# Will this change to a Trainium2 kernel pass its check?

The kernel runs 3 model parts in a row (tinystar, lstm, stablelm) on the 8 cores of one Trainium2 chip. It is written with Tile and Bass and kept as a source tree under src/, which a build step joins into one file. The check builds it, runs it in the instruction-level simulator with the race detector on, and compares the outputs with a reference. The source before the change passes.

## The change

~~~diff
--- a/src/common/norm.py
+++ b/src/common/norm.py
@@ -1,15 +1,21 @@
 from src.common.types import ALU, F32, P
 STATS, MOMENTS = 6, 2
-def normalize(core, out, x, width, eps, tag, chunk=384):
-    arena, nc = core.arena, core.nc
-    n = width // chunk
-    stats = arena.tile("small", [P, n, STATS], F32, at=0, name=f"{tag}_stats")
-    for i in range(n):
-        nc.vector.bn_stats(stats[:, i, :], x[:, i * chunk : (i + 1) * chunk])
-    moments = arena.tile("small", [P, MOMENTS], F32, at=128, name=f"{tag}_moments")
-    nc.vector.bn_aggr(moments[:], stats[:])
-    rstd = arena.tile("small", [P, 1], F32, at=160, name=f"{tag}_rstd")
-    nc.gpsimd.tensor_scalar(rstd[:], moments[:, 1:2], eps, None, ALU.add)
-    nc.gpsimd.tensor_tensor(rstd[:], rstd[:], core.half[:], ALU.pow)
-    nc.vector.tensor_scalar(out, x, moments[:, 0:1], rstd[:], ALU.subtract, ALU.mult)
+class Stats:
+    def __init__(self, core, x, width, tag, chunk=384):
+        self.core, self.x, self.chunk, self.tag, self.taken = core, x, chunk, tag, 0
+        self.tile = core.arena.tile("small", [P, width // chunk, STATS], F32, at=0, name=f"{tag}_stats")
+    def take(self):
+        i = self.taken
+        self.core.nc.vector.bn_stats(self.tile[:, i, :], self.x[:, i * self.chunk : (i + 1) * self.chunk])
+        self.taken += 1
+    def normalize(self, out, eps):
+        core, nc, arena = self.core, self.core.nc, self.core.arena
+        while self.taken < self.tile.shape[1]:
+            self.take()
+        moments = arena.tile("small", [P, MOMENTS], F32, at=128, name=f"{self.tag}_moments")
+        nc.vector.bn_aggr(moments[:], self.tile[:])
+        rstd = arena.tile("small", [P, 1], F32, at=160, name=f"{self.tag}_rstd")
+        nc.gpsimd.tensor_scalar(rstd[:], moments[:, 1:2], eps, None, ALU.add)
+        nc.gpsimd.tensor_tensor(rstd[:], rstd[:], core.half[:], ALU.pow)
+        nc.vector.tensor_scalar(out, self.x, moments[:, 0:1], rstd[:], ALU.subtract, ALU.mult)
 
--- a/src/common/vectors.py
+++ b/src/common/vectors.py
@@ -14,7 +14,7 @@
         view = self.rows[:].rearrange("n (p k) -> n k p", k=self.blocks)
         for k in range(self.blocks):
             core.nc.tensor.transpose(bank[:, k, :], view[:, k, :], core.consts.eye[0:n, 0:n])
-        core.nc.vector.tensor_copy(self.tile[:], bank[:])
+        core.nc.scalar.copy(self.tile[:], bank[:])
     def at(self, name, i, j):
         row = self.first[name] + i
         return self.tile[:, j, row : row + 1]
--- a/src/schedule.py
+++ b/src/schedule.py
@@ -36,17 +36,20 @@
             ])
         keys = Keys(core, "turn_keys")
         def idle(norm):
-            if norm == "m0":
+            if norm == "a0":
+                core.gains.turn("total")
+            elif norm == "m0":
                 first.extend(lstm_state.turn_state(core, *late[0], keys.role, "narrow"))
                 first.append(lstm_weights.turn_gate_biases(core, "up"))
+                core.stable_gains.turn("queries")
+                core.warm(4, "total")
             elif norm == "a1":
-                core.stable_gains.turn("total")
                 keys.turn_groups(1, "SS")
+                core.warm(3, "up_in")
             elif norm == "m1":
                 keys.turn_groups(1, "SS")
-        x, lstm_input = tinystar.run(core, x, load_rest, idle)
-        y0 = handover.round_output(core, x)
-        lstm_input.send_first(y0)
+                core.warm(5, "total")
+        y0, lstm_input = tinystar.run(core, x, load_rest, idle)
         keys.role = "late"
         core.nc.scalar.preload_act_table(ACT.Exp)
         core.stream.run_ahead(30)
--- a/src/stablelm/project.py
+++ b/src/stablelm/project.py
@@ -1,5 +1,5 @@
 from src.common.matmul import accumulate
-from src.common.norm import normalize
+from src.common.norm import Stats
 from src.common.types import ACT, ALU, BF16, F32, P, X
 from src.stablelm.config import BLOCKS, EPS, HEAD, HEADS, MINE, ROTARY, SEQS, UNIQUE
 def take_rows(core, rows):
@@ -10,7 +10,7 @@
     return x
 def normed(core, x):
     xn = core.arena.tile("sxn", [P, UNIQUE], BF16, name="sxn")
-    normalize(core, xn[:], x[:], UNIQUE, EPS, "s", chunk=512)
+    Stats(core, x[:], UNIQUE, "s", chunk=512).normalize(xn[:], EPS)
     return xn
 def turned(core, xn):
     arena, nc = core.arena, core.nc
--- a/src/tinystar/ffn.py
+++ b/src/tinystar/ffn.py
@@ -1,6 +1,6 @@
 from src.common.exchange import PairExchange
 from src.common.matmul import accumulate
-from src.common.types import ACT, ALU, BF16, F32, P
+from src.common.types import ACT, BF16, F32, P
 from src.tinystar.config import HIDDEN, KT, TOKENS, WIDTH
 from src.tinystar.output import HALVES
 from src.tinystar.weights import CHUNKS
@@ -8,8 +8,9 @@
 PER_BANK = 3
 def open_exchange(core, i):
     h = core.arena.tile("h_in", [P, KT, TOKENS], BF16, name=f"h_in{i}")
-    sums = core.arena.tile("partial_in", [P, WIDTH], F32, name=f"partial_in{i}")
-    return PairExchange(core, [h[:], sums[:]]), h, sums
+    sums = [core.arena.tile("sums_in", [P, WIDTH // 2], BF16, at=WIDTH * n, name=f"sums_in{i}{n}") for n in range(2)]
+    outs = [h, *sums]
+    return PairExchange(core, [out[:] for out in outs]), outs
 def up(core, i, h, weights, hid, role):
     nc = core.nc
     for group in range(BLOCKS // PER_BANK):
@@ -21,32 +22,35 @@
         for j in blocks:
             bias = core.gains.at("b_up", CHUNKS * i + j // KT, j % KT)
             nc.scalar.activation(hid[:, j, :], bank[:, j % PER_BANK, :], ACT.Gelu_apprx_tanh, bias=bias)
-def down(core, i, weights, hid, role, half, bias=False):
-    lo, hi = HALVES[half]
+def down(core, i, weights, hid, role, half, first=None, between=None):
+    nc, (lo, hi) = core.nc, HALVES[half]
     bank = core.arena.bank(role, [P, WIDTH // 2], F32, turn=half, name=f"{role}{i}_bank{half}")
     pairs = [(hid[:, k, :], weights[k // KT][:, k % KT, lo:hi]) for k in range(BLOCKS)]
-    if bias:
-        pairs.insert(0, (core.consts.ones[0:1, 0:TOKENS], core.rows.at("b_down", WIDTH * i + lo, hi - lo)))
-    accumulate(core.nc, bank[:], pairs)
+    if first:
+        pairs.insert(0, first)
+    accumulate(nc, bank[:], pairs[: BLOCKS // 2], stop=False)
+    if between:
+        between()
+    accumulate(nc, bank[:], pairs[BLOCKS // 2 :], start=False, stop=first is None)
     return bank
-def feed_forward(core, i, x, h, exchange, h_in, sums_in):
+def feed_forward(core, i, h, exchange, outs, finish, between=None):
     arena, nc = core.arena, core.nc
     core.stream.open(f"h{i}", exchange.send(h[:], 0))
     own, other = (arena.tile("hid", [P, BLOCKS, TOKENS], BF16, at=3072 * n, name=f"hid{i}{n}") for n in range(2))
     ups = [core.stream.get(f"up{i}{j}", ahead=0) for j in range(CHUNKS)]
     downs = [core.stream.get(f"down{i}{j}", ahead=0) for j in range(CHUNKS)]
-    core.stream.run_ahead(4)
+    core.stream.run_ahead(8)
     up(core, i, h, ups, own, "up")
-    up(core, i, h_in, ups, other, "up_in")
-    partial = arena.tile("partial", [P, WIDTH], F32, name=f"partial{i}")
+    up(core, i, outs[0], ups, other, "up_in")
     for half, copy in enumerate((nc.vector.tensor_copy, nc.scalar.copy)):
-        lo, hi = HALVES[half]
-        copy(partial[:, lo:hi], down(core, i, downs, other, "down_in", half)[:])
-    core.stream.open(f"sums{i}", exchange.send(partial[:], 1))
-    banks = [down(core, i, downs, own, "down", half, bias=True) for half in range(2)]
-    core.stream.run_ahead(4)
+        partial = arena.tile("partial", [P, WIDTH // 2], BF16, at=WIDTH * half, name=f"partial{i}{half}")
+        copy(partial[:], down(core, i, downs, other, "down_in", half)[:])
+        marks = exchange.send(partial[:], 1 + half)
+    core.stream.open(f"sums{i}", marks)
+    core.stream.run_ahead(8)
     for half, (lo, hi) in enumerate(HALVES):
-        nc.vector.tensor_tensor(x[:, lo:hi], x[:, lo:hi], banks[half][:], ALU.add)
-        if half == 0:
-            nc.vector.tensor_tensor(x[:], x[:], sums_in[:], ALU.add)
+        bias = core.consts.ones[0:1, 0:TOKENS], core.rows.at("b_down", WIDTH * i + lo, hi - lo)
+        bank = down(core, i, downs, own, "down", half, bias, between if half else None)
+        nc.tensor.matmul(bank[:], core.consts.eye[:], outs[1 + half][:], start=False, stop=True)
+        finish(half, bank)
 
--- a/src/tinystar/handover.py
+++ b/src/tinystar/handover.py
@@ -1,12 +1,29 @@
 from src.common.exchange import Exchange, store_on_first
-from src.common.types import BF16, P
+from src.common.types import ALU, BF16, P
 from src.tinystar.config import KT, TOKENS, WIDTH
+from src.tinystar.output import HALVES
 FIRST, STEP = 32, 12
 PARTS = [(0, 2), *((t, t + 1) for t in range(2, 8))]
-def round_output(core, x):
-    y0 = core.arena.tile("y0", [P, WIDTH], BF16, name="y0")
-    core.nc.vector.tensor_copy(y0[:], x[:])
-    return y0
+class End:
+    def __init__(self, core, x):
+        self.core, self.x = core, x
+        self.y0 = core.arena.tile("y0", [P, WIDTH], BF16, name="y0")
+        self.bank = None
+    def finish(self, half, bank):
+        lo, hi = HALVES[half]
+        self.core.nc.vector.tensor_tensor(self.y0[:, lo:hi], self.x[:, lo:hi], bank[:], ALU.add)
+        if half:
+            self.turn(range(KT // 2, KT))
+    def turn_first(self):
+        self.bank = self.core.arena.bank("narrow", [P, KT, TOKENS], BF16, turn=0, name="y0t_bank")
+        self.turn(range(KT // 2))
+    def turn(self, blocks):
+        for k in blocks:
+            self.core.nc.tensor.transpose(self.bank[:, k, :], self.y0[:, k * P : (k + 1) * P], self.core.consts.eye[:])
+    def send(self):
+        lstm_input = Input(self.core)
+        lstm_input.send_first(self.bank)
+        return self.y0, lstm_input
 class Input:
     def __init__(self, core):
         self.core, self.tiles, self.packed, at = core, [], [], 0
@@ -17,11 +34,8 @@
         self.exchange = Exchange(core, [self.out(0)])
     def out(self, part):
         return self.tiles[part][:].rearrange("p r k m -> p r (k m)")
-    def send_first(self, y0):
-        arena, nc, at = self.core.arena, self.core.nc, 0
-        bank = arena.bank("narrow", [P, KT, TOKENS], BF16, turn=0, name="y0t_bank")
-        for k in range(KT):
-            nc.tensor.transpose(bank[:, k, :], y0[:, k * P : (k + 1) * P], self.core.consts.eye[:])
+    def send_first(self, bank):
+        arena, nc = self.core.arena, self.core.nc
         lo, hi = FIRST, FIRST + STEP * PARTS[0][1]
         first = arena.tile("y0t", [P, KT, hi - lo], BF16, at=0, name="y0t_first")
         nc.vector.tensor_copy(first[:], bank[:, :, lo:hi])
--- a/src/tinystar/layer.py
+++ b/src/tinystar/layer.py
@@ -1,12 +1,14 @@
+from functools import partial
 from concourse import bass
-from src.common.types import BF16, F32, P
+from src.common.norm import Stats
+from src.common.types import ALU, BF16, F32, P
 from src.common.exchange import Exchange
 from src.tinystar.attend import Attention
 from src.tinystar.config import HEAD, HEADS, LAYERS, TOKENS, WIDTH
-from src.tinystar.handover import Input
+from src.tinystar.handover import End
 from src.tinystar.project import keys_and_values, normed, queries
 from src.tinystar.ffn import feed_forward, open_exchange
-from src.tinystar.output import attention_output
+from src.tinystar.output import HALVES, attention_output
 def load_tokens(core, ins):
     raw = core.arena.tile("x_first", [P, WIDTH], BF16, name="x_first")
     rows = ins["tinystar_x"].rearrange("(m c) d -> c m d", c=8)
@@ -26,17 +28,18 @@
 def run(core, x, load_rest, idle):
     raw, x = x, core.arena.tile("x", [P, WIDTH], F32, name="x")
     core.warm(26, "wide")
+    stats = Stats(core, raw[:], WIDTH, "a0")
     for i in range(LAYERS):
         every = core.arena.tile("kv_all", [P, 8, 2 * HEAD], BF16, name=f"kv_all{i}")
         exchange = Exchange(core, [every[:]])
-        before = None if i else lambda: core.gains.turn("total")
-        h = normed(core, x if i else raw, i, "g_a", "b_a", f"a{i}", before)
+        h = normed(core, stats, i, "g_a", "b_a", lambda: idle(f"a{i}"))
         if i == 0:
             core.nc.scalar.copy(x[:], raw[:])
             qt, kt = padded(core)
         keys_and_values(core, i, h, every, exchange)
-        exchange, h_in, sums_in = open_exchange(core, i)
-        core.warm(3, "turn_keys")
+        exchange, outs = open_exchange(core, i)
+        if i == 0:
+            core.warm(3, "turn_keys")
         queries(core, i, h, qt)
         attention = Attention(core, i, qt, kt)
         if i == 0:
@@ -45,12 +48,17 @@
             load_rest()
         attention.take(every)
         mix = attention.run()
-        attention_output(core, i, x, mix)
-        idle(f"m{i}")
-        h = normed(core, x, i, "g_m", "b_m", f"m{i}")
-        feed_forward(core, i, x, h, exchange, h_in, sums_in)
-        if i == LAYERS - 1:
-            lstm_input = Input(core)
-        idle(f"a{i + 1}")
-    return x, lstm_input
+        stats = Stats(core, x[:], WIDTH, f"m{i}")
+        attention_output(core, i, x, mix, stats)
+        h = normed(core, stats, i, "g_m", "b_m", lambda: idle(f"m{i}"))
+        if i < LAYERS - 1:
+            stats = Stats(core, x[:], WIDTH, f"a{i + 1}")
+            feed_forward(core, i, h, exchange, outs, partial(add, core, x, stats))
+    end = End(core, x)
+    feed_forward(core, i, h, exchange, outs, end.finish, end.turn_first)
+    return end.send()
+def add(core, x, stats, half, bank):
+    lo, hi = HALVES[half]
+    core.nc.vector.tensor_tensor(x[:, lo:hi], x[:, lo:hi], bank[:], ALU.add)
+    stats.take()
 
--- a/src/tinystar/output.py
+++ b/src/tinystar/output.py
@@ -2,12 +2,14 @@
 from src.common.types import ALU, F32, P
 from src.tinystar.config import PAIRS, TOKENS, WIDTH
 HALVES = columns(WIDTH, WIDTH // 2)
-def attention_output(core, i, x, mix):
+def attention_output(core, i, x, mix, stats):
     w, nc = core.stream.get(f"o{i}"), core.nc
-    core.warm(4, "total")
-    for turn, (lo, hi) in enumerate(HALVES):
-        bank = core.arena.bank("queries", [P, WIDTH // 2], F32, turn=turn, name=f"o{i}_bank{turn}")
-        pairs = [(mix[:, k, :], w[:, k, lo:hi]) for k in range(PAIRS)]
-        accumulate(nc, bank[:], pairs + [(core.consts.ones[0:1, 0:TOKENS], core.rows.at("b_o", WIDTH * i + lo, hi - lo))])
+    banks = [core.arena.bank("queries", [P, WIDTH // 2], F32, turn=n, name=f"o{i}_bank{n}") for n in range(2)]
+    for bank, (lo, hi) in zip(banks, HALVES):
+        nc.tensor.matmul(bank[:], core.consts.ones[0:1, 0:TOKENS], core.rows.at("b_o", WIDTH * i + lo, hi - lo), start=True, stop=False)
+    core.warm(3, "total")
+    for bank, (lo, hi) in zip(banks, HALVES):
+        accumulate(nc, bank[:], [(mix[:, k, :], w[:, k, lo:hi]) for k in range(PAIRS)], start=False)
         nc.vector.tensor_tensor(x[:, lo:hi], x[:, lo:hi], bank[:], ALU.add)
+        stats.take()
 
--- a/src/tinystar/plan.py
+++ b/src/tinystar/plan.py
@@ -13,7 +13,7 @@
     ("rows", 9728),
     ("wkv", 1536),
 ]
-IN_RING = [("h_in", 1536), ("partial", 3072), ("partial_in", 3072)]
+IN_RING = [("h_in", 1536), ("partial", 1536), ("sums_in", 1536)]
 SHARED = {"const_raw": "hid", "kv": "mixed", "x_first": "mix", "gains_rows": "x"}
 BANKS = {
     "wide": (0, 2, 2),
--- a/src/tinystar/project.py
+++ b/src/tinystar/project.py
@@ -1,16 +1,12 @@
 from src.common.matmul import accumulate
-from src.common.norm import normalize
 from src.common.transpose import turn_blocks
 from src.common.types import BF16, F32, P
 from src.tinystar.config import BLOCK_TOKENS, EPS, HEAD, KT, PAIRS, TOKENS, WIDTH
-def normed(core, x, i, gain, bias, tag, before=None):
-    arena = core.arena
+def normed(core, stats, i, gain, bias, before):
+    arena, tag = core.arena, stats.tag
     xn = arena.tile("xn", [P, WIDTH], BF16, name=f"{tag}_xn")
-    normalize(core, xn[:], x[:], WIDTH, EPS, tag)
-    if before:
-        before()
-    else:
-        core.warm(7, "total")
+    stats.normalize(xn[:], EPS)
+    before()
     h = arena.tile("h", [P, KT, TOKENS], BF16, name=f"{tag}_h")
     view = xn[:].rearrange("t (p k) -> t k p", k=KT)
     column = lambda name: lambda k: core.gains.at(name, i, k)
~~~

## Review

The diff replaces partial_in by two sums_in tiles and shrinks IN_RING in src/tinystar/plan.py from three entries of 1536, 3072 and 3072 bytes. Which lines of src/ name IN_RING, SHARED, BANKS, partial_in, y0 or x_first, and so decide where these tiles lie?

~~~text
$ grep -rnE 'IN_RING|SHARED|BANKS|partial_in|"y0"|"x_first"|"small"|"h_in"|"partial"|"ring"' src
src/tinystar/handover.py:7:    y0 = core.arena.tile("y0", [P, WIDTH], BF16, name="y0")
src/tinystar/layer.py:11:    raw = core.arena.tile("x_first", [P, WIDTH], BF16, name="x_first")
src/tinystar/plan.py:16:IN_RING = [("h_in", 1536), ("partial", 3072), ("partial_in", 3072)]
src/tinystar/plan.py:17:SHARED = {"const_raw": "hid", "kv": "mixed", "x_first": "mix", "gains_rows": "x"}
src/tinystar/plan.py:18:BANKS = {
src/tinystar/ffn.py:10:    h = core.arena.tile("h_in", [P, KT, TOKENS], BF16, name=f"h_in{i}")
src/tinystar/ffn.py:11:    sums = core.arena.tile("partial_in", [P, WIDTH], F32, name=f"partial_in{i}")
src/tinystar/ffn.py:41:    partial = arena.tile("partial", [P, WIDTH], F32, name=f"partial{i}")
src/tinystar/attend.py:33:            self.negmax[b] = self.core.arena.tile("small", [P, TILES], BF16, at=192 + 32 * b, name=f"max{self.i}{b}")
src/tinystar/attend.py:73:        rec = core.arena.tile("small", [P, TILES], F32, at=320 + 32 * (self.closed % 2), name=f"rec{self.i}{b}")
src/common/norm.py:6:    stats = arena.tile("small", [P, n, STATS], F32, at=0, name=f"{tag}_stats")
src/common/norm.py:9:    moments = arena.tile("small", [P, MOMENTS], F32, at=128, name=f"{tag}_moments")
src/common/norm.py:11:    rstd = arena.tile("small", [P, 1], F32, at=160, name=f"{tag}_rstd")
src/common/arena.py:1:from src.common.plan import BANKS, BANK_BYTES, SPOTS
src/common/arena.py:15:        first, width, slots = BANKS[role]
src/common/stream.py:39:            spot, at = "ring", self.slot % SLOTS * SLOT
src/common/plan.py:8:BANKS = tinystar.BANKS | lstm.BANKS | stablelm.BANKS
src/common/plan.py:23:    ("small", 1024),
src/common/plan.py:27:KEYS = lay(RING, [("ring", SLOT * (SLOTS + 1))])
src/common/plan.py:29:lay(RING + SLOT * SLOTS, tinystar.IN_RING, KEYS)
src/common/plan.py:35:for table in (tinystar.SHARED, stablelm.SHARED):
src/lstm/plan.py:11:BANKS = {"gates": (0, 1, 3), "rows": (3, 1, 1)}
src/lstm/weights.py:12:        Load("w_in", [P, KT, 4, P], gate_blocks(ins["lstm_w_in"], pid), "ring", WEIGHTS["w_in"]),
src/lstm/weights.py:13:        Load("w_back", [P, KT, 4, P], gate_blocks(ins["lstm_w_back"], pid), "ring", WEIGHTS["w_back"]),
src/lstm/weights.py:14:        Load("lstm_o", [P, KT, P], [(whole, ins["lstm_w_o"][:, :].rearrange("(k p) n -> p k n", p=P))], "ring", WEIGHTS["lstm_o"]),
src/stablelm/project.py:55:    out = arena.tile("small", [P, HEADS], F32, at=384, name="new_scores")
src/stablelm/plan.py:3:    ("y0", 1536),
src/stablelm/plan.py:12:SHARED = {"weight_sums": "smix_all", "y2_mine": "v_new", "smix": "spread_max"}
src/stablelm/plan.py:32:BANKS = {"late": (5, 1, 2), "qk": (7, 1, 1), "odd": (4, 1, 1)}
src/stablelm/plan.py:37:        return "ring", WEIGHTS["sq"] + 4096 * (group - 2)
src/stablelm/plan.py:38:    return ("ring", 4096 * (group - 4)) if group < 8 else ("keys", 4096 * (group - 8))
src/stablelm/weights.py:8:    out = [Load(f"s{k}", [P, KT, MINE], halves(k), "ring", WEIGHTS[f"s{k}"], run=512) for k in ("q", "k", "v")]
src/stablelm/weights.py:10:    return out + [Load("so", [P, KT, MINE], [(whole, o)], "ring", WEIGHTS["so"])]
src/stablelm/softmax.py:12:    most = arena.tile("small", [P, HEADS], F32, at=448, name="most")
src/stablelm/softmax.py:14:    negative = arena.tile("small", [P, HEADS], BF16, at=480, name="negative")
src/stablelm/softmax.py:44:    shifted = arena.tile("small", [P, HEADS], F32, at=512, name="new_shifted")
src/stablelm/softmax.py:46:    weight = arena.tile("small", [P, HEADS], F32, at=544, name="new_weight")
~~~

The lines show src/common/plan.py lines 27 and 29 laying the ring and IN_RING, and lines 35 and 8 naming SHARED and BANKS; y0 is src/stablelm/plan.py line 3, and the wait on reuse is unseen. Which addresses does src/common/plan.py give to small, h_in, partial and y0, and does it check overlaps?

~~~text
$ cat -n src/common/plan.py | sed -n '1,50p'
1	from src.common.ring import SLOT, SLOTS
2	from src.lstm import plan as lstm
3	from src.stablelm import plan as stablelm
4	from src.tinystar import plan as tinystar
5	SBUF_BYTES = 192 * 1024
6	BANK_BYTES = 2048
7	SPOTS = {}
8	BANKS = tinystar.BANKS | lstm.BANKS | stablelm.BANKS
9	def lay(first, table, limit=SBUF_BYTES):
10	    for name, size in table:
11	        assert name not in SPOTS and first % 32 == 0, name
12	        SPOTS[name] = (first, size)
13	        first += size
14	    assert first <= limit, f"{table[-1][0]} ends at {first}, {first - limit} bytes too far"
15	    return first
16	RING = lay(0, [
17	    ("fixed", 32),
18	    ("consts", 2688),
19	    ("gains", 384),
20	    ("stable_gains", 128),
21	    ("angles", 32),
22	    ("rows_late", 2560),
23	    ("small", 1024),
24	    *lstm.FIXED,
25	    *stablelm.FIXED,
26	])
27	KEYS = lay(RING, [("ring", SLOT * (SLOTS + 1))])
28	WORK = lay(KEYS, [("keys", 65536)])
29	lay(RING + SLOT * SLOTS, tinystar.IN_RING, KEYS)
30	lay(WORK, tinystar.WORK)
31	lay(WORK, lstm.WORK + stablelm.WORK)
32	GAP = RING + stablelm.GAP
33	lay(GAP, stablelm.EARLY, GAP + stablelm.GAP_BYTES)
34	lay(GAP, stablelm.LATE, GAP + stablelm.GAP_BYTES)
35	for table in (tinystar.SHARED, stablelm.SHARED):
36	    for spot, owner in table.items():
37	        SPOTS[spot] = SPOTS[owner]
~~~

The grep also points to src/common/arena.py lines 1 and 15, where a role's BANKS entry becomes a bank. How does the arena place a tile at a spot and offset?

~~~text
$ cat -n src/common/arena.py | sed -n '1,60p'
1	from src.common.plan import BANKS, BANK_BYTES, SPOTS
2	class Arena:
3	    def __init__(self, stack, tc):
4	        self.tc = tc
5	        self.sbuf = stack.enter_context(tc.sbuf_pool(name="arena", bufs=1))
6	        self.psum = stack.enter_context(tc.psum_pool(name="banks", bufs=1))
7	        self.count = 0
8	    def tile(self, spot, shape, dtype, at=0, name=None):
9	        first, size = SPOTS[spot]
10	        need = _free_bytes(shape, dtype)
11	        assert at + need <= size, f"{spot}: {at} + {need} bytes do not fit in {size}"
12	        self.count += 1
13	        return self.sbuf.tile(shape, dtype, name=name or f"{spot}_{self.count}", offset=first + at)
14	    def bank(self, role, shape, dtype, turn=0, name=None):
15	        first, width, slots = BANKS[role]
16	        assert _free_bytes(shape, dtype) <= width * BANK_BYTES, f"{role}: {shape} does not fit in {width} banks"
17	        self.count += 1
18	        bank = first + width * (turn % slots)
19	        return self.psum.tile(shape, dtype, name=name or f"{role}_{self.count}", offset=bank * BANK_BYTES)
20	def _free_bytes(shape, dtype):
21	    size = 4 if "32" in str(dtype) else 2
22	    for n in shape[1:]:
23	        size *= n
24	    return size
~~~

The grep points to src/tinystar/plan.py lines 16 to 18 and src/stablelm/plan.py line 3 for y0. Which bank number, width and slot count does src/tinystar/plan.py give to wide, narrow, total, queries, down, down_in, up and up_in, and which spots stand before IN_RING?

~~~text
$ cat -n src/tinystar/plan.py | sed -n '1,45p'
1	WORK = [
2	    ("kt", 4096),
3	    ("vo", 2048),
4	    ("qt", 3072),
5	    ("x", 3072),
6	    ("xn", 1536),
7	    ("h", 1536),
8	    ("kv_all", 2048),
9	    ("pt", 3072),
10	    ("mix", 1536),
11	    ("mixed", 768),
12	    ("hid", 6144),
13	    ("rows", 9728),
14	    ("wkv", 1536),
15	]
16	IN_RING = [("h_in", 1536), ("partial", 3072), ("partial_in", 3072)]
17	SHARED = {"const_raw": "hid", "kv": "mixed", "x_first": "mix", "gains_rows": "x"}
18	BANKS = {
19	    "wide": (0, 2, 2),
20	    "queries": (0, 1, 2),
21	    "turn_keys": (2, 1, 2),
22	    "narrow": (4, 1, 3),
23	    "total": (7, 1, 1),
24	    "up": (4, 1, 4),
25	    "up_in": (0, 1, 4),
26	    "down_in": (4, 1, 2),
27	    "down": (6, 1, 2),
28	}
~~~

The lines show WORK laid twice from one base (src/common/plan.py lines 30 and 31), and IN_RING one slot from the ring end; arena.tile passes only an offset, and no overlap check between the two WORK tables stands there. The diff now makes y0 before the last feed_forward: in which table of src/stablelm/plan.py does y0 lie, at what offset?

~~~text
$ cat -n src/stablelm/plan.py | sed -n '1,40p'
1	FIXED = [("stable_gains_rows", 2048)]
2	WORK = [
3	    ("y0", 1536),
4	    ("values", 8192),
5	    ("sx", 2048),
6	    ("query_blocks", 2048),
7	    ("v_new", 512),
8	    ("scores", 2048),
9	    ("top", 256),
10	    ("spread_max", 512),
11	]
12	SHARED = {"weight_sums": "smix_all", "y2_mine": "v_new", "smix": "spread_max"}
13	WEIGHTS = {"sk": 0, "sv": 8192, "so": 16384, "sq": 64512}
14	GAP, GAP_BYTES = 24576, 20480
15	EARLY = [
16	    ("sxn", 2048),
17	    ("sh", 4096),
18	    ("qk", 1024),
19	    ("turning", 1024),
20	    ("product", 1024),
21	    ("angles_cast", 64),
22	]
23	LATE = [
24	    ("shifted", 2048),
25	    ("weight_blocks", 4096),
26	    ("new_diagonal", 1024),
27	    ("srec", 2048),
28	    ("smix_half", 2048),
29	    ("smix_all", 4096),
30	    ("y2", 4096),
31	]
32	BANKS = {"late": (5, 1, 2), "qk": (7, 1, 1), "odd": (4, 1, 1)}
33	def values_spot(group):
34	    if group < 2:
35	        return "values", 4096 * group
36	    if group < 4:
37	        return "ring", WEIGHTS["sq"] + 4096 * (group - 2)
38	    return ("ring", 4096 * (group - 4)) if group < 8 else ("keys", 4096 * (group - 8))
~~~

The lines put y0 first in the stablelm WORK, 1536 bytes, so src/common/plan.py line 31 starts it at the shared base plus the sum of the lstm WORK. Which sizes does the lstm plan list, and which tinystar WORK spots, laid from kt at 0, do the y0 bytes and the lstm tiles then cover?

~~~text
$ cat -n src/lstm/plan.py | sed -n '1,20p'
1	FIXED = [("state", 3072), ("cell", 768), ("state_mine", 384), ("h0", 2048), ("c0", 256), ("lstm_b_o", 256), ("gate_bias", 32)]
2	WORK = [
3	    ("xt", 9216),
4	    ("x_mine", 1536),
5	    ("step", 3456),
6	    ("y1_mine", 2048),
7	    ("y1", 4096),
8	    ("y0t", 1408),
9	]
10	WEIGHTS = {"w_in": 46080, "w_back": 54272, "lstm_o": 62464}
11	BANKS = {"gates": (0, 1, 3), "rows": (3, 1, 1)}
~~~

The lstm sizes 9216, 1536, 3456, 2048, 4096 and 1408 add to 21760, so y0 spans 21760 to 23296; kt through mixed add to 22784, where hid starts, so y0 covers the first 512 bytes of hid, made after End(core, x). How does the library treat a tile placed by offset over one still in use?

~~~text
$ grep -rnE 'offset.*(overlap|release|live|pool)|overlap.*(tile|slot|release)|def tile\(|def release|released|deadlock|Deadlock' lib/concourse
(library or docs, not printed)
~~~

That grep does not show what an offset placement does. What do the docs pages say of tiles placed by an explicit offset over each other, and of when the earlier tile is released?

~~~text
$ grep -rnE 'offset=|overlapping|overlaps|implicit(ly)? release|releases? (the|a|its|every)|released (when|at|by|after)|garbage|last (use|access)' docs
(library or docs, not printed)
~~~

The grep points to docs/trainium-docs/programming-models/02-tile.md lines 48 to 65, which say tiles with offsets may overlap and that a tile's first write waits for the last use of tiles written earlier on those bytes. Is that order set by writing or by allocation, and what becomes of an older tile that is used after the newer one is written?

~~~text
$ cat -n docs/trainium-docs/programming-models/02-tile.md | sed -n '46,70p'
(library or docs, not printed)
~~~

Those lines order reuse by writing, so making End early is harmless, yet y0's first write in finish(0) waits for the last use of the last layer's hid tile at offset 0, which half 1 still reads. The transposes of between stand before the later part of those reads. Which lines of src/ set the Tile context, manual_schedule or priority, and so fix the tensor order?

~~~text
$ grep -rnE 'manual_schedule|TileContext|priority|schedule|LAYERS =|BLOCKS =|HIDDEN =|HIDDEN, |def accumulate|reuse_waits|dry_run' src
src/main.py:1:from src.schedule import run
src/tinystar/config.py:1:LAYERS = 2
src/tinystar/config.py:7:HIDDEN = 3072 // 2
src/tinystar/weights.py:3:from src.tinystar.config import HEAD, HIDDEN, KT, WIDTH
src/tinystar/ffn.py:4:from src.tinystar.config import HIDDEN, KT, TOKENS, WIDTH
src/tinystar/ffn.py:7:BLOCKS = HIDDEN // P
src/schedule.py:19:        stack.enter_context(tc.manual_schedule())
src/common/matmul.py:1:def accumulate(nc, out, pairs, start=True, stop=True):
src/stablelm/config.py:4:BLOCKS = UNIQUE // 128
~~~

The grep shows src/schedule.py line 19 entering manual_schedule, LAYERS 2 in src/tinystar/config.py line 1, so the tile is hid10, and BLOCKS is 1536 over P. What does manual_schedule do to the order on one engine: may the tensor engine take the later hid10 matmuls ahead of transposes that are waiting?

~~~text
$ grep -rnE manual_schedule docs/trainium-docs/programming-models/02-tile.md
(library or docs, not printed)
~~~

The matched line 184 of the Tile page says each listed engine, or every engine if none is listed, issues in written order, while Tile still adds data waits. That forbids taking later hid10 matmuls ahead of a waiting transpose. Does the region opened at src/schedule.py line 19 without engines still enclose tinystar.run, and does its code close the region earlier?

~~~text
$ cat -n src/schedule.py | sed -n '12,62p'
12	from src.stablelm.cache import Keys
13	from src.tinystar import handover
14	from src.tinystar import layer as tinystar
15	from src.tinystar import weights as tinystar_weights
16	def run(tc, ins, outs):
17	    with ExitStack() as stack:
18	        core = Core(stack, tc)
19	        stack.enter_context(tc.manual_schedule())
20	        x = tinystar.load_tokens(core, ins)
21	        core.stream = Stream(core, bulk(core, ins))
22	        core.stream.start("q0")
23	        core.load_consts()
24	        core.consts.load("eye")
25	        core.gains = Columns(core, "gains", 6, tinystar_weights.column_vectors(ins), core.nc.scalar)
26	        core.consts.cast("eye")
27	        core.rows = Rows(core, "rows", tinystar_weights.row_vectors(ins), core.nc.scalar)
28	        core.consts.load("step", "spread", "split")
29	        late, first = [], []
30	        def load_rest():
31	            core.stable_gains = Columns(core, "stable_gains", 8, stablelm_weights.column_vectors(ins), core.nc.gpsimd)
32	            rows = lstm_weights.row_vectors(ins, core.pid) + stablelm_weights.row_vectors(ins)
33	            core.rows_late = Rows(core, "rows_late", rows, core.nc.gpsimd)
34	            late.extend([
35	                lstm_state.load_state(core, ins), lstm_weights.load_output_bias(core, ins), stablelm_weights.load_angles(core, ins)
36	            ])
37	        keys = Keys(core, "turn_keys")
38	        def idle(norm):
39	            if norm == "m0":
40	                first.extend(lstm_state.turn_state(core, *late[0], keys.role, "narrow"))
41	                first.append(lstm_weights.turn_gate_biases(core, "up"))
42	            elif norm == "a1":
43	                core.stable_gains.turn("total")
44	                keys.turn_groups(1, "SS")
45	            elif norm == "m1":
46	                keys.turn_groups(1, "SS")
47	        x, lstm_input = tinystar.run(core, x, load_rest, idle)
48	        y0 = handover.round_output(core, x)
49	        lstm_input.send_first(y0)
50	        keys.role = "late"
51	        core.nc.scalar.preload_act_table(ACT.Exp)
52	        core.stream.run_ahead(30)
53	        keys.turn_groups(3)
54	        core.warm(6, "rows")
55	        late_layers(core, Lstm(core, *first, late[1], lstm_input), keys, late[2], y0, outs)
~~~

The answer is that manual_schedule is entered on the ExitStack without engines and tinystar.run stands inside it at line 47, with no earlier close in lines 16 to 55. What remains open is whether Tile holds y0's first write for the whole tile or per byte; the page speaks of the tile's bytes. Does the build find the cycle?

## Verdict

1. The diff writes y0 in End.finish, inside the last feed_forward; before, round_output wrote it after tinystar.run (src/schedule.py:48), when hid was finished.
2. Placement: src/common/plan.py:30-31 lays both WORK tables from one base. The lstm sizes 9216+1536+3456+2048+4096+1408 give 21760, so y0 is 21760-23296. The tinystar spots kt through mixed end at 22784, where hid begins. y0 shares 512 bytes with hid10 (own), the i=1 tile at offset 0.
3. The Tile page (02-tile.md:48) orders reuse by writes: y0's first write waits for the last use of tiles written earlier on its bytes. Making y0 early is harmless; writing it early is not.
4. finish(0) writes y0 before down half 1. Half 1 runs bias and hid blocks 0-4, then turn_first transposes y0, then hid blocks 5-11.
5. manual_schedule (src/schedule.py:19, page line 184) fixes every engine's written order. The transposes wait for y0's write, that write waits for the last hid10 matmul, and that matmul stands behind the transposes on the tensor engine: a cycle.
6. Still open: finish(0) itself touches 21760-22528, below hid, so a per-byte wait would escape; the page's per-tile wording likely rules that out.
7. IN_RING shrinks from 7680 to 4608 bytes from one start, so its limit holds. The bank changes (y0t_bank on bank 4 after down_in) are ordered by the same reuse waits, as far as read; Stats and PairExchange marks were not fully traced and weigh less.

Forecast: deadlock.

## The check

~~~text
tile_stack_tinystar_lstm_stablelm.py: 44 modules, 1586 lines
E   concourse.bass_interp.DeadlockException: Deadlock detected!
E   Tile y0_1957 (needed by I-2592, InstTensorTensor from src/tinystar/handover.py:14) is waiting for a slot of tag 'offset=176736 bytes=1536 bufs=1 align_bytes=32' of pool 'arena' (bufs=1); live tiles on the bytes of that tag's free slots: hid10_2089.
E   If tiles on the same bytes must be live at the same time, give one of them other bytes, for example with offset= or a larger ring window.
Core 0 deadlocked waiting for tile slot y0_1957 (space=SB, bytes=196608, tag=Some("offset=176736 bytes=1536 bufs=1 align_bytes=32_arena_95")) in I-2592
(cores stuck: [0]; every core's waits and its program are in check.log)
1 failed
~~~

## Finding the cause

The check answered that the build finds the cycle, with y0_1957 waiting for hid10_2089, so the wait covers the whole tile. One cure to try is to move y0 off hid. Swapping y0 before y0t would place it at 20352 to 21888, over pt and mix. Which lines of src/ use the pt, mix, mixed and y0t spots or lstm.WORK and stablelm.WORK?

~~~text
$ grep -rnE '"(pt|mix|mixed|kv|y0t|x_first|hid|const_raw)"|\.WORK|SPOTS\[' src
src/tinystar/handover.py:40:        first = arena.tile("y0t", [P, KT, hi - lo], BF16, at=0, name="y0t_first")
src/tinystar/handover.py:44:        rest = arena.tile("y0t", [P, len(PARTS) - 1, KT, STEP], BF16, at=512, name="y0t_rest")
src/tinystar/layer.py:13:    raw = core.arena.tile("x_first", [P, WIDTH], BF16, name="x_first")
src/tinystar/project.py:23:    mine = arena.tile("kv", [P, 2 * HEAD], BF16, name=f"kv{i}")
src/tinystar/plan.py:9:    ("pt", 3072),
src/tinystar/plan.py:10:    ("mix", 1536),
src/tinystar/plan.py:11:    ("mixed", 768),
src/tinystar/plan.py:12:    ("hid", 6144),
src/tinystar/plan.py:17:SHARED = {"const_raw": "hid", "kv": "mixed", "x_first": "mix", "gains_rows": "x"}
src/tinystar/ffn.py:39:    own, other = (arena.tile("hid", [P, BLOCKS, TOKENS], BF16, at=3072 * n, name=f"hid{i}{n}") for n in range(2))
src/tinystar/attend.py:9:        self.mix = core.arena.tile("mix", [P, PAIRS, TOKENS], BF16, name=f"mix{i}")
src/tinystar/attend.py:60:        pt = core.arena.tile("pt", [P, ROWS], BF16, at=768 * (j % 4), name=f"pt{self.i}{b}{j}")
src/tinystar/attend.py:77:        mixed = self.mixed[b] = core.arena.tile("mixed", [P, TILES, HEAD], BF16, at=384 * place, name=f"mixed{self.i}{b}")
src/common/arena.py:9:        first, size = SPOTS[spot]
src/common/consts.py:22:            raw = arena.tile("const_raw", [rows, width], F32, at=at, name=name + "_raw")
src/common/plan.py:12:        SPOTS[name] = (first, size)
src/common/plan.py:30:lay(WORK, tinystar.WORK)
src/common/plan.py:31:lay(WORK, lstm.WORK + stablelm.WORK)
src/common/plan.py:37:        SPOTS[spot] = SPOTS[owner]
src/lstm/plan.py:8:    ("y0t", 1408),
~~~

The grep lists them: pt is made at src/tinystar/attend.py line 60, mix at line 9, mixed at line 77, and y0t at src/tinystar/handover.py lines 40 and 44, with WORK read only by src/common/plan.py lines 30 and 31. When are pt and mix last used, ahead of finish(0)?

~~~text
$ cat -n src/tinystar/attend.py | sed -n '1,80p'
1	from src.common.consts import LEFT
2	from src.common.types import ACT, ALU, BF16, F32, P, XY
3	from src.tinystar.config import BLOCK_ROWS, BLOCK_TOKENS, HEAD, PAIRS, PHASE_TOKENS, ROWS, SCALE, TILES, TOKENS
4	ORDER = (2, 3, 1, 0)
5	TOPS = {-1: (3, 0), 1: (3, 1), 3: (3, 2), 6: (1, 0), 7: (1, 1), 8: (1, 2), 9: (0, 0), 10: (0, 1), 11: (0, 2)}
6	class Attention:
7	    def __init__(self, core, i, qt, kt):
8	        self.core, self.i, self.qt, (self.kt1, self.kt2), self.vo = core, i, qt, kt, None
9	        self.mix = core.arena.tile("mix", [P, PAIRS, TOKENS], BF16, name=f"mix{i}")
10	        self.narrow = self.wide = self.closed = 0
11	        self.pt, self.total, self.mixed, self.negmax = {}, {}, {}, {}
12	    def bank(self, role, shape, dtype, name):
13	        turn = getattr(self, role)
14	        setattr(self, role, turn + 1)
15	        return self.core.arena.bank(role, shape, dtype, turn=turn, name=f"{name}_{self.i}")
16	    def take(self, every):
17	        core, nc = self.core, self.core.nc
18	        self.vo = core.vo
19	        for half in range(2):
20	            bank = self.bank("narrow", [HEAD, 4, P], BF16, f"kt{half}")
21	            for j in range(4):
22	                nc.tensor.transpose(bank[:, j, :], every[:, 4 * half + j, 0:HEAD], core.consts.eye[:])
23	            blocks = slice(4 * half, 4 * half + 4)
24	            (nc.scalar.copy if half else nc.vector.tensor_copy)(self.kt1[0:HEAD, blocks, :], bank[:])
25	        nc.gpsimd.tensor_copy(self.kt2[0:HEAD, :, :], self.kt1[0:HEAD, :, :])
26	        nc.gpsimd.tensor_copy(self.vo[:, :, 0:HEAD], every[:, :, HEAD : 2 * HEAD])
27	    def diagonal(self, row, j, n):
28	        lo = LEFT + row - BLOCK_ROWS * j
29	        return self.core.consts.spread[:, lo : lo + n]
30	    def top(self, b, t):
31	        nc, consts = self.core.nc, self.core.consts
32	        if t == 0:
33	            self.negmax[b] = self.core.arena.tile("small", [P, TILES], BF16, at=192 + 32 * b, name=f"max{self.i}{b}")
34	        row = ROWS * b + P * t
35	        last = (row + P - 1) // BLOCK_ROWS
36	        bank = self.bank("wide", [P, 8, P], F32, f"s{b}{t}")
37	        for lo in range(0, last + 1, 4):
38	            hi = min(lo + 4, last + 1)
39	            masked = [j for j in range(lo, hi) if row < BLOCK_ROWS * (j + 1)]
40	            nc.tensor.matmul(bank[:, lo:hi, :], self.qt[:, row : row + P], self.kt1[:, lo:hi, :], start=True, stop=not masked)
41	            for j in masked:
42	                nc.tensor.matmul(bank[:, j, :], self.diagonal(row, j, P), consts.step[:], start=False, stop=j == masked[-1])
43	        nc.vector.tensor_reduce(self.negmax[b][:, t : t + 1], bank[:, 0 : last + 1, :], XY, ALU.max, negate=True)
44	    def spread_tops(self, b):
45	        core, nc = self.core, self.core.nc
46	        turned = self.bank("narrow", [TILES, P], BF16, f"maxt{b}")
47	        nc.tensor.transpose(turned[:], self.negmax[b][:], core.consts.eye[:])
48	        out = self.qt[HEAD : HEAD + 3, ROWS * b : ROWS * (b + 1)].rearrange("t (u r) -> t u r", u=TILES)
49	        source = turned[:].unsqueeze(1).to_broadcast([TILES, TILES, P])
50	        nc.vector.tensor_tensor(out, source, core.consts.split[:].rearrange("t (u r) -> t u r", u=TILES), ALU.mult)
51	    def weights(self, b, j):
52	        core, nc = self.core, self.core.nc
53	        first = P if j == 2 * b + 1 else 0
54	        n, row = ROWS - first, ROWS * b + first
55	        bank = self.bank("narrow", [P, ROWS], F32, f"t{b}{j}")
56	        masked = max(0, min(BLOCK_ROWS * (j + 1) - row, n))
57	        nc.tensor.matmul(bank[:, 0:n], self.kt2[:, j, :], self.qt[:, row : row + n], start=True, stop=not masked)
58	        if masked:
59	            nc.tensor.matmul(bank[:, 0:masked], core.consts.step[:], self.diagonal(row, j, masked), start=False, stop=True)
60	        pt = core.arena.tile("pt", [P, ROWS], BF16, at=768 * (j % 4), name=f"pt{self.i}{b}{j}")
61	        nc.scalar.activation(pt[:, first:ROWS], bank[:, 0:n], ACT.Exp, scale=SCALE)
62	        self.pt[j] = pt
63	    def gather_values(self, b, j):
64	        core, nc = self.core, self.core.nc
65	        if j == 0:
66	            self.total[b] = core.arena.bank("total", [P, TILES, HEAD + 1], F32, name=f"o{self.i}{b}")
67	        for t in range(1 if j == 2 * b + 1 else 0, TILES):
68	            last = 2 * b if t == 0 else 2 * b + 1
69	            nc.tensor.matmul(self.total[b][:, t, :], self.pt[j][:, P * t : P * (t + 1)], self.vo[:, j, 0 : HEAD + 1],
70	                             start=j == 0 and t == 0, stop=j == last, skip_group_check=True)
71	    def close(self, b):
72	        core, nc, total = self.core, self.core.nc, self.total[b]
73	        rec = core.arena.tile("small", [P, TILES], F32, at=320 + 32 * (self.closed % 2), name=f"rec{self.i}{b}")
74	        nc.vector.reciprocal(rec[:], total[:, :, HEAD])
75	        place = self.closed % 2
76	        self.closed += 1
77	        mixed = self.mixed[b] = core.arena.tile("mixed", [P, TILES, HEAD], BF16, at=384 * place, name=f"mixed{self.i}{b}")
78	        wide = rec[:].unsqueeze(2).to_broadcast([P, TILES, HEAD])
79	        nc.vector.tensor_tensor(mixed[:], total[:, :, 0:HEAD], wide, ALU.mult)
80	    def turn(self, b):
~~~

The same grep points to src/tinystar/handover.py lines 40 and 44 for y0t. In what order does the changed handover write y0, read x and the bank, write y0t and send, and could a y0t that moves to 21888 wait for a hid tile that is still to be read?

~~~text
$ cat -n src/tinystar/handover.py | sed -n '1,70p'
1	from src.common.exchange import Exchange, store_on_first
2	from src.common.types import ALU, BF16, P
3	from src.tinystar.config import KT, TOKENS, WIDTH
4	from src.tinystar.output import HALVES
5	FIRST, STEP = 32, 12
6	PARTS = [(0, 2), *((t, t + 1) for t in range(2, 8))]
7	class End:
8	    def __init__(self, core, x):
9	        self.core, self.x = core, x
10	        self.y0 = core.arena.tile("y0", [P, WIDTH], BF16, name="y0")
11	        self.bank = None
12	    def finish(self, half, bank):
13	        lo, hi = HALVES[half]
14	        self.core.nc.vector.tensor_tensor(self.y0[:, lo:hi], self.x[:, lo:hi], bank[:], ALU.add)
15	        if half:
16	            self.turn(range(KT // 2, KT))
17	    def turn_first(self):
18	        self.bank = self.core.arena.bank("narrow", [P, KT, TOKENS], BF16, turn=0, name="y0t_bank")
19	        self.turn(range(KT // 2))
20	    def turn(self, blocks):
21	        for k in blocks:
22	            self.core.nc.tensor.transpose(self.bank[:, k, :], self.y0[:, k * P : (k + 1) * P], self.core.consts.eye[:])
23	    def send(self):
24	        lstm_input = Input(self.core)
25	        lstm_input.send_first(self.bank)
26	        return self.y0, lstm_input
27	class Input:
28	    def __init__(self, core):
29	        self.core, self.tiles, self.packed, at = core, [], [], 0
30	        for first, stop in PARTS:
31	            n = STEP * (stop - first)
32	            self.tiles.append(core.arena.tile("xt", [P, 8, KT, n], BF16, at=at, name=f"xt{first}"))
33	            at += 16 * KT * n
34	        self.exchange = Exchange(core, [self.out(0)])
35	    def out(self, part):
36	        return self.tiles[part][:].rearrange("p r k m -> p r (k m)")
37	    def send_first(self, bank):
38	        arena, nc = self.core.arena, self.core.nc
39	        lo, hi = FIRST, FIRST + STEP * PARTS[0][1]
40	        first = arena.tile("y0t", [P, KT, hi - lo], BF16, at=0, name="y0t_first")
41	        nc.vector.tensor_copy(first[:], bank[:, :, lo:hi])
42	        self.packed = [first[:].rearrange("p k m -> p (k m)")]
43	        self.core.stream.open("xt", self.send(0, self.exchange, 0))
44	        rest = arena.tile("y0t", [P, len(PARTS) - 1, KT, STEP], BF16, at=512, name="y0t_rest")
45	        nc.vector.tensor_copy(rest[:], bank[:, :, hi:].rearrange("p k (t m) -> p t k m", m=STEP))
46	        self.packed += [rest[:, i].rearrange("p k m -> p (k m)") for i in range(len(PARTS) - 1)]
47	    def send(self, part, exchange, place):
48	        return exchange.send(self.packed[part], "R p f -> S p R f", part=place)
49	    def part_of(self, t):
50	        return next((i, t - first) for i, (first, stop) in enumerate(PARTS) if t < stop)
51	    def at(self, t, k):
52	        part, place = self.part_of(t)
53	        return self.tiles[part][:, :, k % KT, STEP * place : STEP * (place + 1)]
54	def send_output(core, y0):
55	    rows = core.nc.dram_tensor("y0_first", [8 * P, WIDTH], BF16)
56	    slots = rows[:, :].rearrange("(m c) d -> c m d", c=8)
57	    Exchange(core, firsts=[(rows[:, :], lambda rank: slots[rank])]).send_to_first({0: y0[:]})
58	    return rows
59	def store_output(core, rows, out):
60	    store_on_first(core, core.nc.sync, out[:, :], rows[:, :])
~~~

The offsets of xt, step, y1_mine and y1 stay as they are if y0 stands just before y0t. Which lines of src/ make the y0 and lstm tiles or hold y0 in use, so that y0 at 20352 meets none of them?

~~~text
$ grep -rnE 'y0|"xt"|"x_mine"|"step"|"y1_mine"|"y1"' src
src/tinystar/handover.py:10:        self.y0 = core.arena.tile("y0", [P, WIDTH], BF16, name="y0")
src/tinystar/handover.py:14:        self.core.nc.vector.tensor_tensor(self.y0[:, lo:hi], self.x[:, lo:hi], bank[:], ALU.add)
src/tinystar/handover.py:18:        self.bank = self.core.arena.bank("narrow", [P, KT, TOKENS], BF16, turn=0, name="y0t_bank")
src/tinystar/handover.py:22:            self.core.nc.tensor.transpose(self.bank[:, k, :], self.y0[:, k * P : (k + 1) * P], self.core.consts.eye[:])
src/tinystar/handover.py:26:        return self.y0, lstm_input
src/tinystar/handover.py:32:            self.tiles.append(core.arena.tile("xt", [P, 8, KT, n], BF16, at=at, name=f"xt{first}"))
src/tinystar/handover.py:40:        first = arena.tile("y0t", [P, KT, hi - lo], BF16, at=0, name="y0t_first")
src/tinystar/handover.py:43:        self.core.stream.open("xt", self.send(0, self.exchange, 0))
src/tinystar/handover.py:44:        rest = arena.tile("y0t", [P, len(PARTS) - 1, KT, STEP], BF16, at=512, name="y0t_rest")
src/tinystar/handover.py:54:def send_output(core, y0):
src/tinystar/handover.py:55:    rows = core.nc.dram_tensor("y0_first", [8 * P, WIDTH], BF16)
src/tinystar/handover.py:57:    Exchange(core, firsts=[(rows[:, :], lambda rank: slots[rank])]).send_to_first({0: y0[:]})
src/tinystar/layer.py:46:            core.consts.cast("step", "spread", "split")
src/schedule.py:28:        core.consts.load("step", "spread", "split")
src/schedule.py:52:        y0, lstm_input = tinystar.run(core, x, load_rest, idle)
src/schedule.py:58:        late_layers(core, Lstm(core, *first, late[1], lstm_input), keys, late[2], y0, outs)
src/common/consts.py:13:            ("step", step[bass.ds(core.pid, 1), :, :].squeeze(0)),
src/lstm/step.py:24:            core.arena.tile("step", [P, SEQS], F32, at=384 * n, name=f"{name}{t}") for n, name in enumerate(names))
src/lstm/output.py:9:        self.tile = core.arena.tile("x_mine", [P, STEPS, SEQS], BF16, name="x_mine")
src/lstm/output.py:24:    rows = core.arena.tile("y1", [SEQS, 8, EARLY, P], BF16, name="y1_early")
src/lstm/layer.py:15:        self.rows = core.arena.tile("y1_mine", [SEQS, STEPS, P], BF16, name="y1_mine")
src/lstm/layer.py:27:        last = self.core.arena.tile("xt", [P, KT, SEQS], BF16, name="last_state")
src/lstm/plan.py:3:    ("xt", 9216),
src/lstm/plan.py:4:    ("x_mine", 1536),
src/lstm/plan.py:5:    ("step", 3456),
src/lstm/plan.py:6:    ("y1_mine", 2048),
src/lstm/plan.py:7:    ("y1", 4096),
src/lstm/plan.py:8:    ("y0t", 1408),
src/late.py:7:def late_layers(core, lstm, keys, angles, y0, outs):
src/late.py:31:            kept = handover.send_output(core, y0)
src/loads.py:21:        Gate("xt"), *keys[6:8], sq, sk, sv, *keys[8:], *values[0:2], so,
src/stablelm/plan.py:3:    ("y0", 1536),
~~~

The lines show pt filled and mix made in attention, y0 written in src/tinystar/handover.py line 14, and y0t at lines 40 to 46 in send_first; the read ended at src/tinystar/attend.py line 80, so the last reader of mix is the matmul of attention_output in the diff. Does y0 between y1 and y0t clear the cycle?

Tile y0_1957 waits at src/tinystar/handover.py line 14 for a slot that hid10_2089 holds. The lstm WORK sums to 21760, so y0 occupies 21760 to 23296 above WORK and meets hid, which starts at 22784. The change writes y0 in End.finish(0), between the two halves of down, while hid10 is still to be read by half 1. The second part of those matmuls stands behind the transposes of turn_first, which read y0, and manual_schedule keeps that written order. The wait covers the whole tile, although half 0 of y0 touches no hid byte. Before the change y0 was written after both halves. Laid before y0t, y0 covers 20352 to 21888, over pt and mix, and y0t moves to 21888, written only after half 1.

~~~diff
--- a/src/lstm/plan.py
+++ b/src/lstm/plan.py
@@ -5,6 +5,7 @@
     ("step", 3456),
     ("y1_mine", 2048),
     ("y1", 4096),
+    ("y0", 1536),
     ("y0t", 1408),
 ]
 WEIGHTS = {"w_in": 46080, "w_back": 54272, "lstm_o": 62464}
--- a/src/stablelm/plan.py
+++ b/src/stablelm/plan.py
@@ -1,6 +1,5 @@
 FIXED = [("stable_gains_rows", 2048)]
 WORK = [
-    ("y0", 1536),
     ("values", 8192),
     ("sx", 2048),
     ("query_blocks", 2048),
~~~

The build should get past the write of y0, since pt and mix have had their last use before the last feed_forward. The stablelm tiles keep their offsets, and y0t waits for hid10 only after the down matmuls. The check likely passes; a second fault hidden behind this deadlock remains possible.

~~~text
tile_stack_tinystar_lstm_stablelm.py: 44 modules, 1586 lines
Relative error of output 0 in the simulator: 4.582e-03
Relative error of output 1 in the simulator: 4.905e-03
Relative error of output 2 in the simulator: 5.959e-03
1 passed
~~~

The fix was run again with one part left out at a time (lines of the changed kernel):
- src/lstm/plan.py:8: needed; without it: E   KeyError: 'y0'
- src/stablelm/plan.py:3: needed; without it: E   AssertionError: y0

## Why

The change makes End.finish(0) in src/tinystar/handover.py write y0 between the two halves of down. The plans laid the last 512 bytes of y0 on the first 512 of hid, and half 1 still reads hid10. Under manual_schedule in src/schedule.py, the later of those matmuls stand behind turn_first's transposes, which read y0: a cycle. The failed build bears out the slot wait, y0_1957 on hid10_2089; its message names no transposes, so the runs do not isolate their part. Laying y0 between y1 and y0t, over pt and mix, passed with the written order unchanged.

Here y0 partly on hid's bytes held in the source before the change, written after both halves of down, and failed when written between them, while y0 on bytes of pt and mix held with that earlier write.

Read before the verdict: src/common/plan.py:1-50, src/common/arena.py:1-60, src/tinystar/plan.py:1-45, src/stablelm/plan.py:1-40, src/lstm/plan.py:1-20, docs/trainium-docs/programming-models/02-tile.md:46-70, src/schedule.py:12-62.
